# Will this change to a Trainium2 kernel pass its check?

The kernel runs 3 model parts in a row (tinystar, lstm, stablelm) on the 8 cores of one Trainium2 chip. It is written with Tile and Bass and kept as a source tree under src/, which a build step joins into one file. The check builds it, runs it in the instruction-level simulator with the race detector on, and compares the outputs with a reference. The source before the change passes.

## The change

~~~diff
--- a/src/common/stream.py
+++ b/src/common/stream.py
@@ -1,5 +1,6 @@
 RING = 10
 RUN, LONG = 512, 1536
+PAUSE = 600
 def split(out, in_, n):
     return [(out[:, i:i + n], in_[:, i:i + n]) for i in range(0, out.shape[1], n)]
 class Load:
@@ -33,6 +34,9 @@
         self.loads, self.sent = [], 0
     def add(self, loads):
         self.loads += loads
+    def behind(self, s, lane, n):
+        s.sp.wait(lane, n)
+        self.lanes.nc.sync.nop(cycle_cnt=PAUSE)
     def pump(self, s, n=1):
         for load in self.loads[self.sent:self.sent + n]:
             lane = self.rings[self.sent % RING]
--- a/src/duet.py
+++ b/src/duet.py
@@ -90,22 +90,22 @@
         low, high, y0, y1 = (0, 1), (2, 3), list(self.outputs.y0.values()), self.outputs.y1
         return (
             (self.second_drive, self.pump(3), self.drive(1, low), self.warm(2), self.turn(6)),
-            (self.drive(1, high), self.own_inputs, self.pump(2), self.drive(2, low), self.own_rows(0), self.first_rows(0), self.warm(4, 7), self.decode.prepare,
+            (self.drive(1, high), self.own_inputs, self.pump(3), self.drive(2, low), self.own_rows(0), self.first_rows(0), self.warm(4, 7), self.decode.prepare,
              self.turn(6)),
             (self.pump(2), self.drive(2, high), self.drive(3, low + high), self.fold(2)),
-            (self.pump(2), self.turned, self.qkv(0), self.qkv(1), self.own_rows(2), self.stored(*y0[:2])),
-            (self.own_columns, self.pump(4), self.rotate, self.own_rows(3), self.queries, self.scores(0), self.rows(0), self.scores(1)),
-            (self.pump(3), self.scores(2), self.qkv(2), self.rows(1), self.weigh(0), self.scores(3), self.weigh(1), self.rows(2), self.spread(0),
-             self.stored(*y0[2:4])),
-            (self.pump(1), self.mixed(0), self.rows(3), self.spread(1), self.weigh(2), self.mixed(1), self.weigh(3), self.spread(2), self.own_rows(4)),
-            (self.taken(0), self.finished(0), self.mixed(2), self.spread(3), self.own_rows(5), self.mixed(3), self.stored(*y0[4:], *y1[:2])),
+            (self.pump(3), self.turned, self.qkv(0), self.qkv(1), self.stored(*y0[:2])),
+            (self.own_columns, self.pump(3), self.rotate, self.qkv(2), self.queries, self.scores(0), self.rows(0)),
+            (self.pump(3), self.scores(1), self.own_rows(2), self.weigh(0), self.scores(2), self.rows(1), self.spread(0), self.weigh(1), self.stored(*y0[2:4])),
+            (self.pump(2), self.scores(3), self.rows(2), self.mixed(0), self.rows(3), self.weigh(2), self.spread(1), self.own_rows(3)),
+            (self.mixed(1), self.taken(0), self.finished(0), self.weigh(3), self.spread(2), self.mixed(2), self.spread(3), self.mixed(3), self.own_rows(4, 5),
+             self.stored(*y0[4:], y1[0])),
         )
     def sends(self):
         ls, sl, out = self.ls, self.sl, self.outputs
         first = lambda n, *rows: [lambda: self.exchange.to_first(*(out.rows(ls, i) for i in rows), kept=[out.tokens(ls, n)])]
         store = lambda *ns: [lambda: out.store_tokens(*ns)]
-        behind = (first(0), first(1), [], first(2) + store(0, 1), first(3, 0), first(4) + store(2, 3), first(5, 1),
-                  store(4, 5) + [lambda i=i: out.store_rows(i) for i in range(2)])
+        behind = (first(0), first(1), [], first(2) + store(0, 1), first(3, 0), first(4) + store(2, 3), first(5),
+                  store(4, 5) + [lambda: out.store_rows(0)])
         return [([lambda: self.exchange.gather(sl.x[:], ls.first[:])] if n == 2 else [], b) for n, b in enumerate(behind)]
     def run(self, outputs):
         self.outputs = outputs
@@ -115,7 +115,7 @@
             start.start_state(s, arena, c, ls)
             c.table(s, Act.Exp)
         for n, (pieces, sends) in enumerate(zip(self.pieces(), self.sends())):
-            steps.run(lanes, arena, c, ls, n, self.exchange, pieces, sends, ahead.get(n, {}))
+            steps.run(lanes, arena, c, ls, n, self.stream, self.exchange, pieces, sends, ahead.get(n, {}))
             if n == 2:
                 with Section(lanes, "statistics") as s:
                     heads.statistics(s, sl)
@@ -130,11 +130,11 @@
             self.exchange.gather(sl.mixall[half][:].rearrange("p r u b -> p r (u b)"), sl.mixt[half][:].rearrange("p u b -> p (u b)"))
         output.run(lanes, arena, sl, 0)
         output.run(lanes, arena, sl, 1)
-        rows = [outputs.rows(ls, i) for i in (2, 3)]
+        rows = [outputs.rows(ls, i) for i in (1, 2, 3)]
         last = [(sl.y2all[half][part], sl.y2[half][part], lambda r, half=half, part=part: sl.y2all[half][part, r, :], range(8))
                 for half, part in enumerate((slice(0, 64), slice(64, 128)))]
-        self.exchange.to_first(rows[0], last[0], rows[1], last[1], settle=ls.y0[:])
-        for i in (2, 3):
+        self.exchange.to_first(*rows[:2], last[0], rows[2], last[1], settle=ls.y0[:])
+        for i in (1, 2, 3):
             outputs.store_rows(i)
         for half in range(2):
             outputs.store_last(sl.y2all[half], half)
--- a/src/lstm/steps.py
+++ b/src/lstm/steps.py
@@ -1,6 +1,6 @@
 from src.common.order import Section
 from src.lstm import cell
-def run(lanes, arena, c, p, n, exchange, pieces, sends, ahead):
+def run(lanes, arena, c, p, n, stream, exchange, pieces, sends, ahead):
     i, t = divmod(n, 2)
     with Section(lanes, f"step{n}") as s:
         s.early(s.pe, arena.pairs[cell.PAIR[i]])
@@ -21,8 +21,7 @@
         s.give(p.w_back.name, s.pe)
         s.done(s.pe, p.w_back, state, arena.pairs[cell.PAIR[i]])
         s.stated = s.dve.n
-        s.sp.wait(s.dve, s.stated)
-        lanes.nc.sync.nop(cycle_cnt=600)
+        stream.behind(s, s.dve, s.stated)
         for piece in pieces:
             piece(s)
     for send in sends[0]:
--- a/src/schedule.py
+++ b/src/schedule.py
@@ -24,15 +24,15 @@
     slots = ts.slots.tensors
     for i, load in enumerate(values[12:]):
         load.over(sl.keys[i])
-    for i, slot in ((0, 5), (2, 2), (4, 3), (6, 4)):
+    for i, slot in ((0, 1), (2, 2), (4, 3), (6, 4)):
         for load in values[i:i + 2]:
             load.over(slots[slot])
     w_back, w_in, h0a, h0b, c0, b_in, b_out, w_own = lstm_load.loads(ins, c, ls)
-    for slot, loads in ((0, w_q), (1, w_k), (6, (c0, *w_v))):
+    for slot, loads in ((0, w_q), (5, w_k), (6, (c0, *w_v))):
         for load in loads:
             load.over(slots[slot])
-    return [*first, *second[:3], w_back, w_in, h0a, h0b, b_in, b_out, w_own, *second[3:], c0, *values[:2], *keys[:12], *w_q, *keys[12:15], *w_v, *w_k,
-            keys[15], *values[2:12], *w_o, *values[12:]]
+    return [*first, *second[:3], w_back, w_in, h0a, h0b, b_in, b_out, w_own, *second[3:], c0, *w_k, *keys[:12], *w_q, *keys[12:15], *w_v,
+            keys[15], *values[:12], w_o[0], *values[12:], w_o[1]]
 def run(tc, ins, outs):
     nc = tc.nc
     arena, lanes = Arena(nc), Lanes(tc, DMAS)
--- a/src/stablelm/plan.py
+++ b/src/stablelm/plan.py
@@ -2,7 +2,7 @@
 from src.common.norm import STATS
 from src.stablelm.config import BATCH, CHUNK, GROUPS, HALF, HEADS, KT, OWN, PER, ROT, RUN
 KB = 1024
-VALUES = (("ring", 45 * KB), ("ring", 18 * KB), ("ring", 27 * KB), ("ring", 36 * KB), ("raw", 0), ("ring", 0), ("keys", 0), ("keys", 8 * KB))
+VALUES = (("ring", 9 * KB), ("ring", 18 * KB), ("ring", 27 * KB), ("ring", 36 * KB), ("raw", 0), ("ring", 0), ("keys", 0), ("keys", 8 * KB))
 class Plan:
     def __init__(self, arena):
         const = arena.region("const", skip=14 * KB + 512)
@@ -16,8 +16,8 @@
         self.stack = const.take("sl_stack", [P, OWN // HEADS], BF16)
         self.place = const.take("sl_place", [P, PER], F32)
         self.quarter = const.take("sl_quarter", [P, GROUPS], F32)
-        self.w = [arena.region("ring", skip=skip * KB).take(f"sl_w{n}", [P, KT, OWN], BF16) for n, skip in (("q", 0), ("k", 9), ("v", 54))]
-        self.w_o = arena.region("ring", skip=9 * KB).take("sl_w_o", [P, KT, OWN], BF16)
+        self.w = [arena.region("ring", skip=skip * KB).take(f"sl_w{n}", [P, KT, OWN], BF16) for n, skip in (("q", 0), ("k", 45), ("v", 54))]
+        self.w_o = arena.region("ring", skip=45 * KB).take("sl_w_o", [P, KT, OWN], BF16)
         keys = arena.region("keys")
         self.keys = [keys.take(f"sl_k{i}", [P, CHUNK, P, 2], BF16) for i in range(BATCH // CHUNK)]
         keys = arena.region("keys", skip=P)
--- a/src/tinystar/layers.py
+++ b/src/tinystar/layers.py
@@ -1,16 +1,16 @@
 from src.tinystar import attend, ffn, project, start
 from src.tinystar.config import LAYERS
 def run(lanes, arena, c, p, stream, exchange, ins, vectors, y, beside):
-    gap = start.run(lanes, arena, c, p, stream, ins, *vectors, beside.vectors)
+    gap = start.run(lanes, arena, c, p, stream, ins, *vectors)
     for l in range(LAYERS):
         project.run(lanes, arena, c, p, l, stream, ((5, 0), (2, 3))[l])
         exchange.gather(p.kvall[l][:], p.kv[:])
         if l == 0:
-            start.later(lanes, arena, c, p, gap)
+            start.later(lanes, arena, c, p, gap, beside.vectors)
         attend.run(lanes, arena, c, p, l, stream, (10, 12)[l])
         if l == 0:
             start.second_vectors(lanes, arena, c, p, beside.columns)
             ffn.run(lanes, arena, c, p, l, stream, exchange, (1, 1, 0), lambda s: attend.clear(s, p))
         else:
-            ffn.run(lanes, arena, c, p, l, stream, exchange, (2, 5, 2), beside.hidden, y, beside.wait, beside.hand_over)
+            ffn.run(lanes, arena, c, p, l, stream, exchange, (2, 5, 0), beside.hidden, y, beside.wait, beside.hand_over)
 
--- a/src/tinystar/project.py
+++ b/src/tinystar/project.py
@@ -68,7 +68,7 @@
         tiles = normed(s, arena, c, p, l, G_A, B_A, x, columns)
         s.done(s.dve, p.mv, p.xn, x)
         keys_values(s, arena, p, l, tiles)
-        s.sp.wait(s.dve, s.dve.n)
+        stream.behind(s, s.dve, s.dve.n)
         stream.pump(s, loads[0])
         s.done(s.pe, p.xn, c.ident)
         w = p.slots.take()
--- a/src/tinystar/start.py
+++ b/src/tinystar/start.py
@@ -26,7 +26,7 @@
     s.done(s.dve, gap, p.mask, c.core)
     s.done(s.act, p.maskt, arena.pairs[3])
     s.done(s.pe, arena.pairs[3])
-def run(lanes, arena, c, p, stream, ins, vectors, others, more):
+def run(lanes, arena, c, p, stream, ins, vectors, others):
     nc = lanes.nc
     gap = arena.region("act", skip=36 * 1024).take("gap", [P, 2 * P], F32)
     gaps(nc, gap)
@@ -46,11 +46,11 @@
         load.other_vectors(s, ins, p, 0, others)
         load.first_vectors(s, ins, p, 1, others)
         load.other_vectors(s, ins, p, 1, others)
-        more(s)
     return gap
-def later(lanes, arena, c, p, gap):
+def later(lanes, arena, c, p, gap, more):
     with Section(lanes, "masks") as s:
         masks(s, arena, c, p, gap)
+        more(s)
         s.done(s.pe, p.mask, c.ident)
 def second_vectors(lanes, arena, c, p, more):
     with Section(lanes, "vectors") as s:
~~~

## Review

The diff moves sl_w_k, sl_w_o and values[0:2] within the ring region and reorders the load stream. This look reads src/stablelm/plan.py, whose lines the diff changes, to find which tiles lie at which ring offsets.

~~~text
$ cat -n src/stablelm/plan.py | sed -n '1,75p'
1	from src.common.types import BF16, F32, P
2	from src.common.norm import STATS
3	from src.stablelm.config import BATCH, CHUNK, GROUPS, HALF, HEADS, KT, OWN, PER, ROT, RUN
4	KB = 1024
5	VALUES = (("ring", 45 * KB), ("ring", 18 * KB), ("ring", 27 * KB), ("ring", 36 * KB), ("raw", 0), ("ring", 0), ("keys", 0), ("keys", 8 * KB))
6	class Plan:
7	    def __init__(self, arena):
8	        const = arena.region("const", skip=14 * KB + 512)
9	        self.rows = const.take("sl_rows", [2 * KT, P], BF16)
10	        self.gain = const.take("sl_gain", [P, KT], F32)
11	        self.shift = const.take("sl_shift", [P, KT], BF16)
12	        self.shifted = const.take("sl_shifted", [P, 6], F32)
13	        self.bias = const.take("sl_bias", [P, 3 * OWN], BF16)
14	        self.cs16 = const.take("sl_cs16", [P, 4, ROT], BF16)
15	        self.cs = const.take("sl_cs", [P, 4, ROT], F32)
16	        self.stack = const.take("sl_stack", [P, OWN // HEADS], BF16)
17	        self.place = const.take("sl_place", [P, PER], F32)
18	        self.quarter = const.take("sl_quarter", [P, GROUPS], F32)
19	        self.w = [arena.region("ring", skip=skip * KB).take(f"sl_w{n}", [P, KT, OWN], BF16) for n, skip in (("q", 0), ("k", 9), ("v", 54))]
20	        self.w_o = arena.region("ring", skip=9 * KB).take("sl_w_o", [P, KT, OWN], BF16)
21	        keys = arena.region("keys")
22	        self.keys = [keys.take(f"sl_k{i}", [P, CHUNK, P, 2], BF16) for i in range(BATCH // CHUNK)]
23	        keys = arena.region("keys", skip=P)
24	        self.raw = [keys.take(f"sl_raw{i}", [P, CHUNK, RUN], BF16) for i in range(BATCH // CHUNK)]
25	        places = [(name, skip + at) for name, skip in VALUES for at in (0, 4 * KB)]
26	        self.values = [arena.region(name, skip=skip).take(f"sl_v{i}", [P, CHUNK, RUN], BF16) for i, (name, skip) in enumerate(places)]
27	        early = arena.region("act")
28	        self.x = early.take("sl_x", [P, 8, P // 2 + STATS], F32)
29	        self.xown = early.take("sl_xown", [P, OWN], BF16)
30	        self.mv = early.take("sl_mv", [P, 2], F32)
31	        self.rstd = early.take("sl_rstd", [P, 1], F32)
32	        self.stat = early.take("sl_stat", [P, 8, GROUPS], F32)
33	        self.ht = arena.region("act", skip=26112).take("sl_ht", [P, KT // 2, P], BF16)
34	        early = arena.region("act", skip=26112 + 4 * KB)
35	        self.qkv = early.take("sl_qkv", [P, 3 * OWN], F32)
36	        self.rot = early.take("sl_rot", [P, 2, 8 * 2 * ROT], F32)
37	        self.qd = early.take("sl_qd", [P, OWN], BF16)
38	        self.qx = early.take("sl_qx", [P, 2, HEADS, BATCH], BF16)
39	        assert early.at <= arena.region("act", skip=36 * KB).at
40	        late = arena.region("act", skip=8 * KB)
41	        self.y2all = [late.take(f"sl_y2all{i}", [P, 8, OWN], BF16) for i in range(2)]
42	        self.xn = arena.region("act", skip=43904).take("sl_xn", [P, HALF], BF16)
43	        dead = arena.region("const", skip=2 * KB)
44	        self.scores = dead.take("sl_scores", [P, GROUPS, P], F32)
45	        self.back = dead.take("sl_back", [P, GROUPS, P], BF16)
46	        self.weights = dead.take("sl_weights", [P, GROUPS, P], BF16)
47	        self.px = [dead.take(f"sl_px{g}", [P, 2, 8, PER], BF16) for g in range(GROUPS)]
48	        self.conv = dead.take("sl_conv", [P, 2, P], F32)
49	        assert dead.at <= arena.region("const", skip=11 * KB).at
50	        late = arena.region("act", skip=16 * KB)
51	        self.m1 = late.take("sl_m1", [P, HEADS, P], BF16)
52	        self.mix32 = late.take("sl_mix32", [P, OWN], F32)
53	        self.mixb = late.take("sl_mixb", [P, OWN], BF16)
54	        self.mixt = [late.take(f"sl_mixt{i}", [P, 2, P // 2], BF16) for i in range(2)]
55	        self.y2 = [late.take(f"sl_y2{i}", [P, OWN], BF16) for i in range(2)]
56	        late = arena.region("act", skip=3 * KB)
57	        self.mixall = [late.take(f"sl_mixall{i}", [P, 8, 2, P // 2], BF16) for i in range(2)]
~~~

The lines, from before the change, show values[0:2] from ring offset 45 KB, sl_w_k and sl_w_o at 9 KB, and values[10:12] from ring offset 0 with sl_w_q; the diff puts values[0:2] at 9 KB and sl_w_k with sl_w_o at 45 KB. They do not show the slots. The src/schedule.py hunk orders the loads: which predecessors does over name for each, and in which order are they sent?

~~~text
$ cat -n src/schedule.py | sed -n '1,80p'
1	from src.common.arena import Arena
2	from src.common.consts import Consts
3	from src.common.exchange import Exchange
4	from src.common.order import Lanes
5	from src.common.stream import RING, Stream, split
6	from src.duet import Duet, Early
7	from src.outputs import Outputs
8	from src.lstm import load as lstm_load
9	from src.lstm.config import STEPS
10	from src.lstm.plan import Plan as LstmPlan
11	from src.stablelm import load as stablelm_load
12	from src.stablelm.keys import Keys
13	from src.stablelm.plan import Plan as StablelmPlan
14	from src.tinystar import layers as tinystar
15	from src.tinystar import load as tinystar_load
16	from src.tinystar.plan import Plan as TinystarPlan
17	SENDS = 2 + 2 * 2 + 2 + STEPS + 6 + 1 + STEPS // 2 + 2 + 2 + 1
18	DMAS = RING + 5
19	def all_loads(ins, c, ts, ls, sl):
20	    first, second = tinystar_load.loads(ins, ts, 0), tinystar_load.loads(ins, ts, 1)
21	    keys = stablelm_load.cache(sl.raw, ins["stablelm_k_past"], lambda out, src: split(out, src, 4))
22	    values = stablelm_load.cache(sl.values, ins["stablelm_v_past"], lambda out, src: split(out, src, 4))
23	    w_q, w_k, w_v, w_o = stablelm_load.weights(ins, sl)
24	    slots = ts.slots.tensors
25	    for i, load in enumerate(values[12:]):
26	        load.over(sl.keys[i])
27	    for i, slot in ((0, 5), (2, 2), (4, 3), (6, 4)):
28	        for load in values[i:i + 2]:
29	            load.over(slots[slot])
30	    w_back, w_in, h0a, h0b, c0, b_in, b_out, w_own = lstm_load.loads(ins, c, ls)
31	    for slot, loads in ((0, w_q), (1, w_k), (6, (c0, *w_v))):
32	        for load in loads:
33	            load.over(slots[slot])
34	    return [*first, *second[:3], w_back, w_in, h0a, h0b, b_in, b_out, w_own, *second[3:], c0, *values[:2], *keys[:12], *w_q, *keys[12:15], *w_v, *w_k,
35	            keys[15], *values[2:12], *w_o, *values[12:]]
36	def run(tc, ins, outs):
37	    nc = tc.nc
38	    arena, lanes = Arena(nc), Lanes(tc, DMAS)
39	    ts, ls, sl = TinystarPlan(arena), LstmPlan(arena), StablelmPlan(arena)
40	    stream = Stream(lanes)
41	    def first(s, c):
42	        tinystar_load.first(s, ins, c, ts, lanes.dma())
43	    c = Consts(lanes, arena, first, (*ts.rows, ls.b_out, sl.bias))
44	    outputs = Outputs(nc, outs, c.pid)
45	    stream.add(all_loads(ins, c, ts, ls, sl))
46	    keys, vectors = Keys(sl), [lanes.dma() for _ in range(2)]
47	    buffers = [*(t[:] for t in (*ts.kvall, *ts.htx, ts.partx, *ls.xt, *ls.state, sl.x, *sl.mixall, *sl.y2all)), *outputs.buffers()]
48	    with Exchange(tc, SENDS, buffers) as exchange:
49	        tinystar.run(lanes, arena, c, ts, stream, exchange, ins, vectors, ls.y0, Early(lanes, arena, c, ls, sl, keys, ins, vectors[1]))
50	        Duet(lanes, arena, c, ls, sl, keys, stream, exchange).run(outputs)
~~~

The src/common/stream.py hunk shows RING = 10 and lanes, and the src/schedule.py hunk calls over. This look reads the whole file: how does a load wait for its predecessor, and for which semaphore and count?

~~~text
$ cat -n src/common/stream.py | sed -n '1,75p'
1	RING = 10
2	RUN, LONG = 512, 1536
3	def split(out, in_, n):
4	    return [(out[:, i:i + n], in_[:, i:i + n]) for i in range(0, out.shape[1], n)]
5	class Load:
6	    def __init__(self, tensor, *copies, run=None):
7	        self.tensor, self.copies, self.names, self.run = tensor, copies, [tensor.name], run
8	    def over(self, *tensors):
9	        self.names += [t.name for t in tensors]
10	        return self
11	class Slots:
12	    def __init__(self, tensors):
13	        self.tensors, self.put, self.got = tensors, 0, 0
14	    def free(self, s, *tensors):
15	        s.hand(s.pe, *tensors)
16	        for t in tensors:
17	            s.give(t.name, s.pe)
18	    def load(self, view, run=RUN):
19	        self.put += 1
20	        t = self.tensors[(self.put - 1) % len(self.tensors)]
21	        return Load(t, *split(t[:], view, 1 if run == RUN else 2), run=run)
22	    def halves(self, low, high, run=RUN):
23	        load, n = self.load(low), 1 if run == RUN else 2
24	        half = load.tensor.shape[0] // 2
25	        return Load(load.tensor, *split(load.tensor[0:half], low, n), *split(load.tensor[half:], high, n), run=run)
26	    def take(self):
27	        self.got += 1
28	        return self.tensors[(self.got - 1) % len(self.tensors)]
29	class Stream:
30	    def __init__(self, lanes):
31	        self.lanes = lanes
32	        self.rings = [lanes.dma() for i in range(RING)]
33	        self.loads, self.sent = [], 0
34	    def add(self, loads):
35	        self.loads += loads
36	    def pump(self, s, n=1):
37	        for load in self.loads[self.sent:self.sent + n]:
38	            lane = self.rings[self.sent % RING]
39	            s.sp.wait(lane, lane.n)
40	            s.claim(s.sp, *load.names)
41	            for out, in_ in load.copies:
42	                s.load(lane, out, in_, run=load.run)
43	            s.hand(lane, load.tensor)
44	            s.arrivals.setdefault(load.tensor.name, []).append((lane, lane.n))
45	            self.sent += 1
~~~

With the diff applied, schedule.py orders values[0:2] over slot 1 and w_k over slot 5; stream.py claims every name of a load on s.sp, then hands the load's tensor on the lane. What claim, hand, give, done, early and arrivals do is not shown. This look reads src/common/order.py, which the imports name: what releases a name, and is a missing release refused?

~~~text
$ cat -n src/common/order.py | sed -n '1,80p'
1	class Lane:
2	    def __init__(self, engine, sem):
3	        self.engine, self.sem, self.n, self.seen = engine, sem, 0, {}
4	    def mark(self, inst, by=1):
5	        inst.then_inc(self.sem, by)
6	        self.n += by
7	        return self.n
8	    def wait(self, other, n):
9	        if n > self.seen.get(other, 0):
10	            self.engine.wait_ge(other.sem, n)
11	            self.seen[other] = n
12	    def wait_self(self):
13	        self.wait(self, self.n)
14	class Lanes:
15	    def __init__(self, tc, dmas):
16	        nc = tc.nc
17	        self.tc, self.nc = tc, nc
18	        self.spare = [tc.alloc_semaphore(f"dma{i}") for i in range(dmas)]
19	        self.pe = Lane(nc.tensor, tc.alloc_semaphore("lane_pe"))
20	        self.act = Lane(nc.scalar, tc.alloc_semaphore("lane_act"))
21	        self.dve = Lane(nc.vector, tc.alloc_semaphore("lane_dve"))
22	        self.pool = Lane(nc.gpsimd, tc.alloc_semaphore("lane_pool"))
23	        self.sp = Lane(nc.sync, None)
24	        self.dmas = []
25	    def dma(self):
26	        lane = Lane(None, self.spare.pop(0))
27	        self.dmas.append(lane)
28	        return lane
29	class Section:
30	    def __init__(self, lanes, name):
31	        self.lanes, self.name, self.keys, self.credits, self.arrivals = lanes, name, {}, {}, {}
32	        self.ends, self.hands, self.banks = {}, [], {}
33	        self.pe, self.act, self.dve, self.pool, self.sp = lanes.pe, lanes.act, lanes.dve, lanes.pool, lanes.sp
34	    def _all(self):
35	        return [self.pe, self.act, self.dve, self.pool, self.sp, *self.lanes.dmas]
36	    def __enter__(self):
37	        for lane in self._all():
38	            lane.n, lane.seen = 0, {}
39	        self.guard = self.lanes.tc.tile_critical(name=self.name, done=self.keys)
40	        self.guard.__enter__()
41	        return self
42	    def done(self, lane, *tensors):
43	        self.banks.update({(lane, t.name): (lane.n, t) for t in tensors if t.name.startswith("banks")})
44	        self.ends.setdefault(lane, {}).update((t.name, t) for t in tensors if not t.name.startswith("banks"))
45	    def hand(self, lane, *tensors, skip=0):
46	        self.hands.append((lane, lane.n + skip, tensors))
47	    def alone(self, c, lane, *tensors):
48	        self.hand(lane, *tensors)
49	        lane.mark(lane.engine.copy(c.spark[:], c.minus_half[:]) if lane is self.act else lane.engine.engine_nop())
50	    def hold(self, lane, n, *tensors):
51	        self.hands.append((lane, n, tensors))
52	        self.early(self.sp, *tensors)
53	    def early(self, lane, *tensors):
54	        lane.engine.clobber_nop([lane.engine.lower_ap(t[:]) for t in tensors])
55	    def give(self, what, lane, n=None):
56	        self.credits.setdefault(what, []).append((lane, lane.n if n is None else n))
57	    def claim(self, lane, *what):
58	        for one in what:
59	            for other, n in self.credits.pop(one, ()):
60	                lane.wait(other, n)
61	    def arrived(self, lane, tensor):
62	        for dma, n in self.arrivals.get(tensor.name, ()):
63	            lane.wait(dma, n)
64	    def load(self, lane, out, in_, *tensors, engine=None, run=None):
65	        cap = {"max_dma_last_dim": run} if run else {}
66	        n = lane.mark((engine or self.lanes.nc.sync).dma_start(out=out, in_=in_, **cap), 16)
67	        if tensors:
68	            self.done(lane, *tensors)
69	        return n
70	    def __exit__(self, *args):
71	        if args[0] is None:
72	            for (lane, _), (n, bank) in self.banks.items():
73	                self.keys.setdefault((lane.sem, n), []).append(bank[:])
74	            for lane, n, tensors in self.hands:
75	                self.keys.setdefault((lane.sem, min(n, lane.n)), []).extend(t[:] for t in tensors)
76	            for lane in self._all():
77	                if lane.n:
78	                    self.keys.setdefault((lane.sem, lane.n), []).extend(t[:] for t in self.ends.get(lane, {}).values())
79	        return self.guard.__exit__(*args)
~~~

This look follows the names sl.w, w_o, values, slots and pump out of the diff through src/: where are those tiles declared, ordered over one another, used, released, and how many loads does each place pump?

~~~text
$ grep -rnE '\.w_o\b|sl\.w\b|\.over\(|sl\.values|sl_v|\.w\[|slots\.(take|free)|Slots\(|\.pump\(|\.region\("(ring|raw)"' src
src/duet.py:32:            self.stream.pump(s, n)
src/duet.py:92:            (self.second_drive, self.pump(3), self.drive(1, low), self.warm(2), self.turn(6)),
src/duet.py:93:            (self.drive(1, high), self.own_inputs, self.pump(2), self.drive(2, low), self.own_rows(0), self.first_rows(0), self.warm(4, 7), self.decode.prepare,
src/duet.py:95:            (self.pump(2), self.drive(2, high), self.drive(3, low + high), self.fold(2)),
src/duet.py:96:            (self.pump(2), self.turned, self.qkv(0), self.qkv(1), self.own_rows(2), self.stored(*y0[:2])),
src/duet.py:97:            (self.own_columns, self.pump(4), self.rotate, self.own_rows(3), self.queries, self.scores(0), self.rows(0), self.scores(1)),
src/duet.py:98:            (self.pump(3), self.scores(2), self.qkv(2), self.rows(1), self.weigh(0), self.scores(3), self.weigh(1), self.rows(2), self.spread(0),
src/duet.py:100:            (self.pump(1), self.mixed(0), self.rows(3), self.spread(1), self.weigh(2), self.mixed(1), self.weigh(3), self.spread(2), self.own_rows(4)),
src/tinystar/start.py:35:        stream.pump(s, 1)
src/tinystar/start.py:37:        stream.pump(s, 1)
src/tinystar/project.py:72:        stream.pump(s, loads[0])
src/tinystar/project.py:74:        w = p.slots.take()
src/tinystar/project.py:80:        p.slots.free(s, w)
src/tinystar/project.py:81:        stream.pump(s, loads[1])
src/tinystar/plan.py:46:        ring = arena.region("ring")
src/tinystar/plan.py:47:        self.slots = Slots([ring.take(f"ts_w{i}", [P, 6, D], BF16) for i in range(7)])
src/tinystar/ffn.py:60:            p.slots.free(s, weights[g - 1])
src/tinystar/ffn.py:76:        w_o = p.slots.take()
src/tinystar/ffn.py:80:        p.slots.free(s, w_o)
src/tinystar/ffn.py:81:        stream.pump(s, loads[0])
src/tinystar/ffn.py:84:    ups, downs = ([p.slots.take() for _ in range(BLOCKS)] for _ in range(2))
src/tinystar/ffn.py:107:        stream.pump(s, loads[1])
src/tinystar/ffn.py:114:        stream.pump(s, loads[2])
src/tinystar/ffn.py:124:        p.slots.free(s, *downs)
src/tinystar/attend.py:135:        stream.pump(s, loads)
src/schedule.py:22:    values = stablelm_load.cache(sl.values, ins["stablelm_v_past"], lambda out, src: split(out, src, 4))
src/schedule.py:26:        load.over(sl.keys[i])
src/schedule.py:29:            load.over(slots[slot])
src/schedule.py:33:            load.over(slots[slot])
src/lstm/plan.py:30:        raw = arena.region("raw")
src/lstm/plan.py:35:        late = arena.region("ring", skip=62 * 1024)
src/stablelm/output.py:11:            last = nc.tensor.matmul(ps, lhsT=p.mixall[half][:, k // 2, k % 2, :], rhs=p.w_o[:, k, :], start=k == 0, stop=k == KT - 1)
src/stablelm/output.py:15:        s.done(s.pe, p.w_o, p.mixall[half], pair)
src/stablelm/plan.py:19:        self.w = [arena.region("ring", skip=skip * KB).take(f"sl_w{n}", [P, KT, OWN], BF16) for n, skip in (("q", 0), ("k", 9), ("v", 54))]
src/stablelm/plan.py:20:        self.w_o = arena.region("ring", skip=9 * KB).take("sl_w_o", [P, KT, OWN], BF16)
src/stablelm/plan.py:26:        self.values = [arena.region(name, skip=skip).take(f"sl_v{i}", [P, CHUNK, RUN], BF16) for i, (name, skip) in enumerate(places)]
src/stablelm/load.py:41:    return [[Load(t, *split(t[:, ks], view(name, ks), 4)) for ks in halves] for t, name in zip((*p.w, p.w_o), "qkvo")]
src/stablelm/heads.py:24:    nc, w = s.lanes.nc, p.w[n]
src/stablelm/heads.py:43:    nc, w = s.lanes.nc, p.w[n]
src/stablelm/heads.py:59:            nc.tensor.matmul(ps, lhsT=p.ht[:, k, :], rhs=p.w[n][:, k, :], start=k == 0, stop=False)
(42 lines in all)
~~~

order.py shows that credits and arrivals live for one section and that a claim without a credit waits for nothing. The grep printed another ring user at src/lstm/plan.py:35 and pump in src/duet.py:32. The duet hunk moves pieces between sections: what does each piece call?

~~~text
$ cat -n src/duet.py | sed -n '10,89p'
10	        self.arena, self.c, self.ls, self.sl, self.keys, self.ins, self.lane = arena, c, ls, sl, keys, ins, vectors
11	    def vectors(self, s):
12	        load.small(s, self.ins, self.sl, self.lane)
13	    def columns(self, s):
14	        load.columns(s, self.arena, self.c, self.sl, 4)
15	    def hidden(self, s):
16	        self.keys.turn(s, 20)
17	    def wait(self, s):
18	        heads.shift(s, self.arena, self.c, self.sl, 0, 4)
19	        heads.fold(s, self.sl, 0)
20	    def hand_over(self, s, ready):
21	        start.turned(s, self.arena, self.c, self.ls, ready)
22	class Duet:
23	    def __init__(self, lanes, arena, c, ls, sl, keys, stream, exchange):
24	        self.lanes, self.arena, self.c, self.ls, self.sl, self.stream, self.exchange = lanes, arena, c, ls, sl, stream, exchange
25	        self.keys, self.decode, self.own = keys, attend.Decode(lanes.nc, arena, c, sl), lanes.dma()
26	    def turn(self, n):
27	        return lambda s: self.keys.turn(s, n)
28	    def pump(self, n, behind=False):
29	        def piece(s):
30	            if behind:
31	                s.sp.wait(s.dve, s.dve.n)
32	            self.stream.pump(s, n)
33	        return piece
34	    def drive(self, i, quarters, step=(0, 1)):
35	        return lambda s: cell.drive(s, self.arena, self.ls, i, quarters, step)
36	    def second_drive(self, s):
37	        self.drive(0, range(4), (1,))(s)
38	    def shift(self, s):
39	        for n in (1, 2):
40	            heads.shift(s, self.arena, self.c, self.sl, n, 3 + n)
41	    def fold(self, n):
42	        return lambda s: heads.fold(s, self.sl, n)
43	    def warm(self, n, bank=5):
44	        def piece(s):
45	            warm(s, self.arena, bank, self.c.ident[:], self.ls.w_back[:, 0, :], n)
46	            s.done(s.pe, self.c.ident)
47	        return piece
48	    def stored(self, *tensors):
49	        return lambda s: s.hold(s.dve, s.stated, *tensors)
50	    def own_inputs(self, s):
51	        project.own_columns(s, self.c, self.ls, s.dve)
52	    def own_rows(self, *steps):
53	        def piece(s):
54	            for n in steps:
55	                project.rows(s, self.arena, self.c, self.ls, n, 7, s.act)
56	        return piece
57	    def first_rows(self, n):
58	        return lambda s: project.first_rows(s, self.arena, self.ls, n, 6)
59	    def own_columns(self, s):
60	        load.own_input(s, self.c, self.sl, self.own)
61	    def qkv(self, part):
62	        return lambda s: heads.project(s, self.arena, self.c, self.sl, part)
63	    def rotate(self, s):
64	        heads.rotate(s, self.sl)
65	    def queries(self, s):
66	        heads.spread(s, self.arena, self.c, self.sl, self.decode)
67	    def scores(self, g):
68	        return lambda s: self.decode.scores(s, g)
69	    def rows(self, *groups):
70	        return lambda s: self.decode.rows(s, *groups)
71	    def weigh(self, g):
72	        return lambda s: self.decode.weigh(s, g)
73	    def spread(self, g):
74	        return lambda s: self.decode.spread(s, g)
75	    def mixed(self, g):
76	        return lambda s: self.decode.mix(s, g)
77	    def taken(self, half):
78	        def piece(s):
79	            self.decode.take(s, 2 * half)
80	            self.decode.take(s, 2 * half + 1)
81	            self.decode.new_weights(s, half)
82	        return piece
83	    def finished(self, half):
84	        return lambda s: self.decode.finish(s, half)
85	    def ahead(self):
86	        return {0: {FORGET: (self.shift, self.fold(1))}, 2: {FORGET: (self.own_rows(1),), IN: (self.first_rows(1),)}}
87	    def turned(self, s):
88	        heads.turned(s, self.arena, self.c, self.sl)
89	    def pieces(self):
~~~

Line 35 of src/lstm/plan.py, printed by the grep, places tiles from ring offset 62 KB and line 30 places others in raw, where values[8:10] lie. Which tiles share bytes with values and weights whose load index moved?

~~~text
$ cat -n src/lstm/plan.py | sed -n '1,50p'
1	from src.common.types import BF16, F32, P
2	from src.common.norm import STATS
3	from src.lstm.config import AHEAD, FT, HID, KT, PER, SEQS, STEPS
4	class Plan:
5	    def inputs(self, n, k):
6	        src = self.xt[0] if n == 0 else self.xt[1]
7	        return src[:].rearrange("p r (n f b) -> p n f r b", f=FT, b=PER)[:, max(n - 1, 0), k]
8	    def __init__(self, arena):
9	        early = arena.region("act", skip=3072)
10	        self.xt = [early.take(f"ls_xt{i}", [P, 8, n * FT * PER], BF16) for i, n in enumerate(AHEAD)]
11	        act = arena.region("act", skip=12 * 1024)
12	        self.state = [act.take(f"ls_state{i}", [P, KT, SEQS], BF16) for i in range(STEPS)]
13	        h0t = act.at
14	        self.h0t = act.take("ls_h0t", [P, KT, SEQS], BF16)
15	        self.xown = arena.place("ls_xown", [P, STEPS, SEQS], BF16, h0t)
16	        act = arena.region("act", skip=36 * 1024)
17	        self.send = [act.take(f"ls_send{i}", [P, SEQS], BF16) for i in range(2)]
18	        self.cell = [act.take(f"ls_cell{i}", [P, SEQS], F32) for i in range(2)]
19	        self.gate = act.take("ls_gate", [P, 4, SEQS], F32)
20	        self.prod = act.take("ls_prod", [P, 2, SEQS], F32)
21	        self.xsend = act.take("ls_xsend", [P, STEPS, FT, PER], BF16)
22	        self.y1 = [act.take(f"ls_y1{i}", [SEQS, 2, P], BF16) for i in range(4)]
23	        self.y0 = arena.region("act", skip=46080).take("y0", [P, FT * P], BF16)
24	        const = arena.region("const", skip=11 * 1024)
25	        self.w_own = const.take("ls_w_own", [P, KT, P], BF16)
26	        self.b_out = const.take("ls_b_out", [P, P], BF16)
27	        self.b_in = const.take("ls_b_in", [4, P], BF16)
28	        self.b_gate = const.take("ls_b_gate", [P, 4], F32)
29	        self.natural = const.take("ls_natural", [SEQS, SEQS], BF16)
30	        raw = arena.region("raw")
31	        self.w_in = raw.take("ls_w_in", [P, KT, 4 * P], BF16)
32	        self.w_back = raw.take("ls_w_back", [P, KT, 4 * P], BF16)
33	        keys = arena.region("keys", skip=60 * 1024 + P)
34	        self.h0 = [keys.take(f"ls_h0{i}", [SEQS, HID // 2], BF16) for i in range(2)]
35	        late = arena.region("ring", skip=62 * 1024)
36	        self.c0 = late.take("ls_c0", [SEQS, P], BF16)
37	        self.first = late.take("ls_first", [P, P // 2 + STATS], F32)
~~~

Order of the pieces per step is known from the duet hunk. This look reads src/stablelm/attend.py, likely the home of the mixed pieces: which values and PSUM does each one read, wait for and release?

~~~text
$ cat -n src/stablelm/attend.py | sed -n '78,155p'
78	        src = p.back[:, g, :].rearrange("p (r s b) -> p r s b", r=2, s=2)
79	        out = p.px[g][:].rearrange("p r (h s) b -> p h r s b", s=2)
80	        s.act.wait(s.dve, s.dve.n)
81	        for h in range(HEADS):
82	            rows = slice(h * PER, (h + 1) * PER)
83	            moves.copy(s, s.dve if h < 2 else s.act, out[rows, h], src[rows])
84	        for lane in (s.act, s.dve):
85	            self.note(s, lane, "spread", g)
86	            s.done(lane, p.stat, p.weights, p.back, p.px[g])
87	    def mix(self, s, g):
88	        nc, p, bank = self.nc, self.p, MIX[g]
89	        s.claim(s.pe, bank)
90	        self.follow(s, s.pe, "spread", g)
91	        ps = self.arena.bank(bank)[:, 0:8 * PER]
92	        for b in range(g * PER, (g + 1) * PER):
93	            values, at = p.values[b // CHUNK], b % PER * 8
94	            s.arrived(s.pe, values)
95	            for pair in range(2):
96	                last = nc.tensor.matmul(ps[:, at:at + 8], lhsT=values[:, b % CHUNK, pair * P:(pair + 1) * P], rhs=p.px[g][:, pair, :, b % PER],
97	                                        start=at == 0 and pair == 0, stop=b % PER == PER - 1 and pair == 1, skip_group_check=True)
98	        s.pe.mark(last)
99	        self.note(s, s.pe, "mixed", g)
100	        s.done(s.pe, p.px[g], self.arena.pairs[bank // 2], *p.values[PARTS * g:PARTS * (g + 1)])
101	    def take(self, s, g):
102	        p, pair = self.p, self.arena.pairs[MIX[g] // 2]
103	        src = self.arena.bank(MIX[g])[:, 0:8 * PER].rearrange("p (b h s) -> p s h b", h=HEADS, s=2)
104	        for t, lane in enumerate((s.act, s.dve)):
105	            rows = slice(t * E, (t + 1) * E)
106	            self.follow(s, lane, "mixed", g)
107	            moves.copy(s, lane, p.m1[rows, :, g * PER:(g + 1) * PER], src[rows, t])
108	            self.note(s, lane, "taken", g)
109	            s.give(MIX[g], lane)
110	            s.done(lane, p.m1, pair)
111	    def new_weights(self, s, half):
112	        rows = slice(half * 64, half * 64 + 64)
113	        for g in (2 * half, 2 * half + 1):
114	            self.follow(s, s.dve, "spread", g)
115	        s.dve.wait_self()
116	        s.claim(s.pe, 6)
117	        s.give(6, s.dve, regroup(s, self.p, self.arena.bank(6), self.p.stat[:, 5, :], self.p.stat[:, 6, :], half, rows))
118	    def finish(self, s, half):
119	        nc, p = self.nc, self.p
120	        rows = slice(half * 64, half * 64 + 64)
121	        for g in (2 * half, 2 * half + 1):
122	            self.follow(s, s.pe, "taken", g)
123	        s.claim(s.pe, 2 + half)
124	        ps = self.arena.bank(2 + half)[rows, 0:OWN]
125	        for h in range(HEADS):
126	            last = nc.tensor.matmul(ps[:, h * E:(h + 1) * E], lhsT=p.m1[:, h, rows], rhs=p.stack[:], start=h == 0, stop=h == 3, skip_group_check=True)
127	        n = s.pe.mark(last)
128	        s.done(s.pe, self.arena.pairs[1])
129	        heads = lambda t: t.rearrange("p (h e) -> p h e", e=E)
130	        new = heads(p.qkv[rows, 2 * OWN:])
131	        s.claim(s.dve, "qkv")
132	        s.dve.wait_self()
133	        s.dve.mark(nc.vector.tensor_tensor(heads(p.mix32[rows, :]), new, p.stat[rows, 6, :].unsqueeze(2).to_broadcast([64, HEADS, E]), Alu.mult))
134	        s.dve.wait_self()
135	        s.dve.wait(s.pe, n)
136	        n = s.dve.mark(nc.vector.tensor_tensor(p.mixb[rows, :], p.mix32[rows, :], ps, Alu.add))
137	        s.done(s.dve, self.arena.pairs[1])
138	        s.claim(s.pe, 7)
139	        s.pe.wait(s.dve, n)
140	        out = self.arena.bank16(7)[:, 0:P]
141	        n = moves.turn(s, self.c, out, [p.mixb[rows, u * P:(u + 1) * P] for u in range(2)], rows)
142	        s.give(7, s.dve, moves.copy_after(s, s.dve, p.mixt[half][:].rearrange("p u b -> p (u b)"), out, (s.pe, n)))
143	        s.done(s.pe, p.m1, p.stack, p.mixb, self.c.ident, self.arena.pairs[3])
144	        s.alone(self.c, s.dve, p.mixt[half])
145	        s.done(s.dve, p.mix32, p.mixb, p.stat, p.qkv, self.arena.pairs[3])
~~~

take writes p.m1 and finish writes mix32 and mixb, from act 16 KB; ls_state starts at act 12 KB and ls_h0t and ls_xown follow. Open hazard: taken(0) now precedes own_rows(4, 5) in step 7. Which tiles does project.rows, named by src/duet.py:55, read per index, and what does it release?

~~~text
$ cat -n src/lstm/project.py | sed -n '1,60p'
1	import concourse.bass as bass
2	from src.common import moves
3	from src.common.norm import beside, features
4	from src.common.types import P
5	from src.lstm.config import AHEAD, FT, KT, PER, SEQS
6	FIRST = (slice(0, SEQS), slice(SEQS, P))
7	def own_columns(s, c, p, lane):
8	    copy = s.lanes.nc.scalar.copy if lane is s.act else s.lanes.nc.vector.tensor_copy
9	    for i, n in enumerate(AHEAD):
10	        src = p.xt[i][:].rearrange("p r (n f b) -> p n f r b", f=FT, b=PER)[:, :, bass.ds(c.pid % FT, 1)]
11	        out = p.xown[:, i:i + n, :].rearrange("p n (f r b) -> p n f r b", f=1, r=8)
12	        lane.mark(copy(out, src))
13	    lane.mark(copy(p.natural[:].rearrange("p (b r) -> p r b", r=8), c.ident[0:SEQS, 0:SEQS].rearrange("p (r b) -> p r b", r=8)))
14	    s.give(p.xown.name, lane)
15	    s.hand(lane, p.xown, p.natural)
16	    s.done(lane, c.ident, *p.xt)
17	def rows(s, arena, c, p, n, bank, lane):
18	    nc, i, t = s.lanes.nc, *divmod(n, 2)
19	    ps = arena.bank(bank)[0:SEQS, 0:P]
20	    s.claim(s.pe, bank, p.xown.name)
21	    for k in range(KT):
22	        nc.tensor.matmul(ps, lhsT=p.state[n][:, k, :], rhs=p.w_own[:, k, :], start=k == 0, stop=False)
23	    nc.tensor.matmul(ps, lhsT=p.xown[:, n, :], rhs=c.ident[:], start=False, stop=False)
24	    k = s.pe.mark(nc.tensor.matmul(ps, lhsT=c.ones[:, 0:SEQS], rhs=p.b_out[:], start=False, stop=True))
25	    s.done(s.pe, p.w_own, p.state[n], p.xown, p.b_out, c.ident, c.ones, arena.pairs[bank // 2])
26	    k = moves.copy_after(s, lane, p.y1[i][:, t, :], ps, (s.pe, k))
27	    s.give(bank, lane, k)
28	    s.give(("rows", n), lane, k)
29	    s.hand(lane, p.y1[i])
30	    s.done(lane, arena.pairs[bank // 2])
31	def first_rows(s, arena, p, n, bank):
32	    nc, part = s.lanes.nc, FIRST[n]
33	    ps = arena.bank(bank)[part, 0:P]
34	    s.claim(s.pe, bank, ("rows", n))
35	    n = s.pe.mark(nc.tensor.matmul(ps, lhsT=p.natural[:, 0:part.stop - part.start], rhs=p.y1[0][:, n, :], start=True, stop=True))
36	    out = p.first[part, :]
37	    s.give(bank, s.dve, moves.copy_after(s, s.dve, features(out), ps, (s.pe, n)))
38	    s.dve.wait_self()
39	    s.dve.mark(nc.vector.bn_stats(beside(out), features(out)))
40	    s.hand(s.pe, p.y1[0])
41	    s.done(s.pe, p.natural, arena.pairs[bank // 2])
42	    s.hand(s.dve, p.first)
43	    s.done(s.dve, arena.pairs[bank // 2])
~~~

Byte offsets need the values of KT, SEQS, STEPS, HEADS, OWN and the bank tables. The plans import KT, SEQS, STEPS, HEADS and OWN from config files. This look greps constants over src/: what is each value, and does ls_state or ls_xown extend past act 16 KB into sl_m1?

~~~text
$ grep -rnE '^(from src.*config|[A-Z][A-Z_]*(, [A-Z_]+)* =)' src
src/main.py:2:EIGHT = ("core_a", "core_b", "hbm")
src/duet.py:6:from src.lstm.config import FORGET, IN
src/outputs.py:2:from src.lstm.config import SEQS, STEPS
src/outputs.py:3:from src.tinystar.config import D
src/outputs.py:4:TOKENS = ((0, 1), (2, 3), (4,), (5,), (6,), (7,))
src/tinystar/layers.py:2:from src.tinystar.config import LAYERS
src/tinystar/config.py:1:LAYERS = 2
src/tinystar/config.py:2:TOKENS, D, HEADS, E, FFN = 1024, 768, 12, 64, 3072
src/tinystar/config.py:3:KT = D // 128
src/tinystar/config.py:4:UT = FFN // 2 // 128
src/tinystar/config.py:5:BLOCKS = UT // KT
src/tinystar/config.py:6:EPS = 1e-5
src/tinystar/config.py:7:SCALE = 0.125
src/tinystar/config.py:8:NEG = -1e30
src/tinystar/config.py:9:JT = 8
src/tinystar/config.py:10:PARTS = (slice(0, 512), slice(512, D))
src/tinystar/config.py:11:GROUPS, PER = 3, 4
src/tinystar/config.py:12:ROWS = 32
src/tinystar/config.py:13:G_A, B_A, G_M, B_M, B_UP, B_Q, B_KV = 0, 6, 12, 18, 24, 36, 48
src/tinystar/config.py:14:VECTORS = 49
src/tinystar/start.py:6:from src.tinystar.config import E, EPS, NEG, PARTS, ROWS
src/tinystar/project.py:6:from src.tinystar.config import B_A, B_KV, B_Q, E, G_A, KT, PARTS, PER, ROWS, SCALE
src/tinystar/project.py:7:Q_BANKS = (4, 5, 1, 2, 3, 6)
src/tinystar/plan.py:3:from src.tinystar.config import B_Q, D, E, G_M, GROUPS, JT, KT, LAYERS, UT, VECTORS
src/tinystar/ffn.py:5:from src.tinystar.config import B_M, B_UP, BLOCKS, D, EPS, G_M, KT, PARTS, UT
src/tinystar/ffn.py:7:UP_BANKS = (4, 5, 0, 1, 4, 5)
src/tinystar/attend.py:5:from src.tinystar.config import E, GROUPS, JT, PER, ROWS, upper
src/tinystar/attend.py:6:FIRST = {3: 0, 2: 6, 1: 2, 0: 2}
src/tinystar/attend.py:7:LATER = {3: 0, 1: 2, 2: 0, 0: 2}
src/tinystar/attend.py:8:UNITS = ((6, 7), (4, 5), (3,), (2,), (1,), (0,))
src/tinystar/load.py:4:from src.tinystar.config import B_A, B_KV, B_M, B_Q, B_UP, BLOCKS, D, E, G_A, G_M, HEADS, KT, SCALE
src/schedule.py:9:from src.lstm.config import STEPS
src/schedule.py:17:SENDS = 2 + 2 * 2 + 2 + STEPS + 6 + 1 + STEPS // 2 + 2 + 2 + 1
src/schedule.py:18:DMAS = RING + 5
src/common/norm.py:4:STATS = 6
src/common/arena.py:2:KB = 1024
src/common/arena.py:3:SIZES = {F32: 4, BF16: 2, U8: 1}
src/common/arena.py:4:REGIONS = {
src/common/arena.py:11:END = 160 * KB + 47616 + 128
src/common/stream.py:1:RING = 10
(86 lines in all)
~~~

project.rows reads state[n] and xown and runs on PE bank 7; it gives back bank 7. The constants grep was cut before src/lstm/config.py, so the overlap with m1 stays open. This look greps src/lstm for them: what are the sizes, and who reads state?

~~~text
$ grep -rnE '^[A-Z][A-Z_0-9, ]* = |project\.rows|state\[|give\(|claim\(|p\.c0|mixed|xown|h0t' src/lstm
src/lstm/config.py:1:STEPS, SEQS, HID = 8, 96, 1024
src/lstm/config.py:2:KT = HID // 128
src/lstm/config.py:3:FT = 6
src/lstm/config.py:4:FIRST_I, PER = 32, 12
src/lstm/config.py:5:IN, FORGET, CELL, OUT = range(4)
src/lstm/config.py:6:AHEAD = (1, STEPS - 1)
src/lstm/start.py:29:    moves.copy_after(s, s.dve, by_core(p.h0t[:]), natural(ps[:, 0:KT * SEQS]), (s.pe, n))
src/lstm/start.py:30:    s.hand(s.dve, p.h0t)
src/lstm/start.py:32:    nc.tensor.transpose(ps[:, 0:SEQS], p.c0[:], c.ident[0:SEQS, 0:SEQS])
src/lstm/start.py:38:    s.done(s.pe, *p.h0, p.c0, p.b_in, c.ident, arena.pairs[2])
src/lstm/project.py:6:FIRST = (slice(0, SEQS), slice(SEQS, P))
src/lstm/project.py:11:        out = p.xown[:, i:i + n, :].rearrange("p n (f r b) -> p n f r b", f=1, r=8)
src/lstm/project.py:14:    s.give(p.xown.name, lane)
src/lstm/project.py:15:    s.hand(lane, p.xown, p.natural)
src/lstm/project.py:20:    s.claim(s.pe, bank, p.xown.name)
src/lstm/project.py:22:        nc.tensor.matmul(ps, lhsT=p.state[n][:, k, :], rhs=p.w_own[:, k, :], start=k == 0, stop=False)
src/lstm/project.py:23:    nc.tensor.matmul(ps, lhsT=p.xown[:, n, :], rhs=c.ident[:], start=False, stop=False)
src/lstm/project.py:25:    s.done(s.pe, p.w_own, p.state[n], p.xown, p.b_out, c.ident, c.ones, arena.pairs[bank // 2])
src/lstm/project.py:27:    s.give(bank, lane, k)
src/lstm/project.py:28:    s.give(("rows", n), lane, k)
src/lstm/project.py:34:    s.claim(s.pe, bank, ("rows", n))
src/lstm/project.py:37:    s.give(bank, s.dve, moves.copy_after(s, s.dve, features(out), ps, (s.pe, n)))
src/lstm/cell.py:3:PAIR = (0, 1, 0, 2)
src/lstm/cell.py:4:ORDER = (FORGET, IN, CELL, OUT)
src/lstm/cell.py:16:    s.claim(s.pe, ("gates", PAIR[i]))
src/lstm/cell.py:27:        last = s.lanes.nc.tensor.matmul(gate(arena, i, t, q), lhsT=p.w_back[:, k, q * P:(q + 1) * P], rhs=state[:, k, :],
src/lstm/cell.py:48:    s.give(("gates", PAIR[i]), s.act)
src/lstm/plan.py:13:        h0t = act.at
src/lstm/plan.py:14:        self.h0t = act.take("ls_h0t", [P, KT, SEQS], BF16)
src/lstm/plan.py:15:        self.xown = arena.place("ls_xown", [P, STEPS, SEQS], BF16, h0t)
src/lstm/steps.py:9:        state = p.state[n - 1] if n else p.h0t
src/lstm/steps.py:21:        s.give(p.w_back.name, s.pe)
src/lstm/steps.py:30:    exchange.gather(p.state[n][:], p.send[t][:])
src/lstm/load.py:17:    return [gate_columns(c.pid, p.w_back, ins["lstm_w_back"]), gate_columns(c.pid, p.w_in, ins["lstm_w_in"]), *h0, Load(p.c0, (p.c0[:], c0)),
~~~

After qkv(2) moves to step 4 and w_k moves to 45 KB, what gives and claims keys and banks, and where is MIX set?

~~~text
$ grep -rnE '^[A-Z][A-Z_0-9, ]* = |give\(|claim\(|self\.note|follow\(|def |project\.rows' src/stablelm
src/stablelm/config.py:1:BATCH, D, HEADS, E, PAST = 128, 2048, 4, 64, 128
src/stablelm/config.py:2:HALF = D // 2
src/stablelm/config.py:3:KT = D // 128
src/stablelm/config.py:4:OWN = HEADS * E
src/stablelm/config.py:5:RUN = 4 * E
src/stablelm/config.py:6:GROUPS, PER = 4, 32
src/stablelm/config.py:7:CHUNK = 8
src/stablelm/config.py:8:PARTS = PER // CHUNK
src/stablelm/config.py:9:ROT = 8
src/stablelm/config.py:10:EPS = 1e-6
src/stablelm/config.py:11:SCALE = 0.125
src/stablelm/output.py:4:def run(lanes, arena, p, half):
src/stablelm/plan.py:4:KB = 1024
src/stablelm/plan.py:5:VALUES = (("ring", 45 * KB), ("ring", 18 * KB), ("ring", 27 * KB), ("ring", 36 * KB), ("raw", 0), ("ring", 0), ("keys", 0), ("keys", 8 * KB))
src/stablelm/plan.py:7:    def __init__(self, arena):
src/stablelm/attend.py:5:SCORES = MIX = (2, 3, 0, 1)
src/stablelm/attend.py:7:    def __init__(self, nc, arena, c, p):
src/stablelm/attend.py:10:    def note(self, s, lane, *key):
src/stablelm/attend.py:12:    def follow(self, s, lane, *key):
src/stablelm/attend.py:15:    def prepare(self, s):
src/stablelm/attend.py:21:    def scores(self, s, g):
src/stablelm/attend.py:23:        s.claim(s.pe, bank, ("gates", bank // 2))
src/stablelm/attend.py:26:            s.claim(s.pe, ("turned", keys.name))
src/stablelm/attend.py:27:        self.follow(s, s.pe, "queries")
src/stablelm/attend.py:34:        self.note(s, s.pe, "scored", g)
src/stablelm/attend.py:36:            s.give(keys.name, s.pe)
src/stablelm/attend.py:38:    def turned_scores(self, g):
src/stablelm/attend.py:40:    def rows(self, s, *groups):
src/stablelm/attend.py:43:            self.follow(s, s.act, "scored", g)
src/stablelm/attend.py:49:            self.note(s, s.pe, "rows", g)
src/stablelm/attend.py:51:    def weigh(self, s, g):
src/stablelm/attend.py:54:        self.follow(s, s.dve, "rows", g)
src/stablelm/attend.py:61:        s.give(SCORES[g], s.act)
src/stablelm/attend.py:62:        self.note(s, s.act, "weighed", g)
src/stablelm/attend.py:65:    def spread(self, s, g):
src/stablelm/attend.py:68:        self.follow(s, s.dve, "weighed", g)
src/stablelm/attend.py:85:            self.note(s, lane, "spread", g)
src/stablelm/attend.py:87:    def mix(self, s, g):
src/stablelm/attend.py:89:        s.claim(s.pe, bank)
src/stablelm/attend.py:90:        self.follow(s, s.pe, "spread", g)
(92 lines in all)
~~~

The grep over src/lstm gave SEQS 96, KT 8 and STEPS 8, so one ls_state takes 1536 bytes. From act 12 KB, state[4] holds 18432 to 19968, which mixb and mixt[0] share. The stablelm listing was cut after line 90 of attend.py, so some claims stay unseen. Does own_rows(4) behind finished(0) read foreign bytes?

## Verdict

1. The diff moves own_rows(4) from step 6 to step 7, behind taken(0) and finished(0).
2. src/lstm/plan.py:11-12 with SEQS = 96, KT = 8: state[4] starts at 12288 + 4 * 1536 = 18432 and ends at 19968. src/stablelm/plan.py:50-54: m1 starts at 16384, mix32 at 17408, mixb at 18432, mixt[0] at 18944 (to 19200). Both lie inside state[4].
3. Before, own_rows(4) read state[4] in step 6, a section ahead of finish(0). state[5], 19968 to 21504, meets y2[1] and not mixb, so own_rows(5) in step 7 was safe.
4. Now src/stablelm/attend.py:136 writes mixb and line 142 writes mixt[0]; then src/lstm/project.py:22 reads state[4] in the same section. The accesses are ordered: PE waits for mixb at line 139, and project.py:20 claims bank 7, which line 142 gives after the mixt[0] copy. So it is likely no race; the bytes belong to other tensors when read.
5. own_rows(2) and own_rows(3) move to steps 5 and 6, still ahead of the writes of step 7.
6. Ring moves: w_k and w_o go to 45 KB, values[0:2] to 9 KB, with over() names changed to match. The pumps of the diff balance: duet plus two, ffn minus two. Release of w_k and w_q before their overwrite and the bank claims were not fully read and stay open.
7. Step 4 weighs most: a bad read, with wrong values the second likely report.

Forecast: bad read.

## The check

~~~text
tile_stack_tinystar_lstm_stablelm.py: 35 modules, 1794 lines
E   concourse.bass_interp.WorkerFailure: Worker process crashed during simulation: 1 (exit code 1), 2 (exit code 1), 3 (exit code 1), 4 (exit code 1), 5 (exit code 1), 6 (exit code 1), 7 (exit code 1), 8 (exit code 1)
E   Worker 1 raised RuntimeError: Attempt to read data for sbuf tensor timed_kernel/ls_state4_150 (id: 63) accessed memory that's potentially conflicting with
E     - timed_kernel/sl_mixb_264 (debug: Some(OpDebugInfo(OpDebugInfoData { op_name: None, tensorizer_id: None, filename: Some("tile_stack_tinystar_lstm_stablelm.py"), lineno: Some(40), bass_funcname: Some("common_arena__Arena.place"), kernel_name: Some("test_tile_stack_tinystar_lstm_stablelm:timed_kernel"), 
E    [len(self.mem_ids) = 191]
E   caused by RuntimeError: in instruction I-5084: OpDebugInfo(OpDebugInfoData { op_name: None, tensorizer_id: None, filename: Some("tile_stack_tinystar_lstm_stablelm.py"), lineno: Some(415), bass_funcname: Some("lstm_project__rows"), kernel_name: Some("test_tile_stack_tinystar_lstm_stablelm:timed_kernel"), 
E   (The other workers' errors are in this exception's `raised`, and on stderr.)
1 failed
~~~

## Finding the cause

The check stopped at the read of ls_state4 in project.rows, over bytes last written through sl_mixb, as the verdict's step 4 has it. One remedy is to move own_rows(4) ahead of finished(0). These lines are of src/duet.py: where do steps 6 and 7 now stand?

~~~text
$ cat -n src/duet.py | sed -n '89,145p'
89	    def pieces(self):
90	        low, high, y0, y1 = (0, 1), (2, 3), list(self.outputs.y0.values()), self.outputs.y1
91	        return (
92	            (self.second_drive, self.pump(3), self.drive(1, low), self.warm(2), self.turn(6)),
93	            (self.drive(1, high), self.own_inputs, self.pump(3), self.drive(2, low), self.own_rows(0), self.first_rows(0), self.warm(4, 7), self.decode.prepare,
94	             self.turn(6)),
95	            (self.pump(2), self.drive(2, high), self.drive(3, low + high), self.fold(2)),
96	            (self.pump(3), self.turned, self.qkv(0), self.qkv(1), self.stored(*y0[:2])),
97	            (self.own_columns, self.pump(3), self.rotate, self.qkv(2), self.queries, self.scores(0), self.rows(0)),
98	            (self.pump(3), self.scores(1), self.own_rows(2), self.weigh(0), self.scores(2), self.rows(1), self.spread(0), self.weigh(1), self.stored(*y0[2:4])),
99	            (self.pump(2), self.scores(3), self.rows(2), self.mixed(0), self.rows(3), self.weigh(2), self.spread(1), self.own_rows(3)),
100	            (self.mixed(1), self.taken(0), self.finished(0), self.weigh(3), self.spread(2), self.mixed(2), self.spread(3), self.mixed(3), self.own_rows(4, 5),
101	             self.stored(*y0[4:], y1[0])),
102	        )
103	    def sends(self):
104	        ls, sl, out = self.ls, self.sl, self.outputs
105	        first = lambda n, *rows: [lambda: self.exchange.to_first(*(out.rows(ls, i) for i in rows), kept=[out.tokens(ls, n)])]
106	        store = lambda *ns: [lambda: out.store_tokens(*ns)]
107	        behind = (first(0), first(1), [], first(2) + store(0, 1), first(3, 0), first(4) + store(2, 3), first(5),
108	                  store(4, 5) + [lambda: out.store_rows(0)])
109	        return [([lambda: self.exchange.gather(sl.x[:], ls.first[:])] if n == 2 else [], b) for n, b in enumerate(behind)]
110	    def run(self, outputs):
111	        self.outputs = outputs
112	        lanes, arena, c, ls, sl, ahead = self.lanes, self.arena, self.c, self.ls, self.sl, self.ahead()
113	        start.send_inputs(ls, self.exchange)
114	        with Section(lanes, "start_state") as s:
115	            start.start_state(s, arena, c, ls)
116	            c.table(s, Act.Exp)
117	        for n, (pieces, sends) in enumerate(zip(self.pieces(), self.sends())):
118	            steps.run(lanes, arena, c, ls, n, self.stream, self.exchange, pieces, sends, ahead.get(n, {}))
119	            if n == 2:
120	                with Section(lanes, "statistics") as s:
121	                    heads.statistics(s, sl)
122	                norm.power(lanes, c, sl, self.exchange.cc.last_trigger)
123	                with Section(lanes, "centre") as s:
124	                    heads.centre(s, sl)
125	        with Section(lanes, "mix") as s:
126	            self.taken(1)(s)
127	            self.finished(1)(s)
128	            self.own_rows(6, 7)(s)
129	        for half in range(2):
130	            self.exchange.gather(sl.mixall[half][:].rearrange("p r u b -> p r (u b)"), sl.mixt[half][:].rearrange("p u b -> p (u b)"))
131	        output.run(lanes, arena, sl, 0)
132	        output.run(lanes, arena, sl, 1)
133	        rows = [outputs.rows(ls, i) for i in (1, 2, 3)]
134	        last = [(sl.y2all[half][part], sl.y2[half][part], lambda r, half=half, part=part: sl.y2all[half][part, r, :], range(8))
135	                for half, part in enumerate((slice(0, 64), slice(64, 128)))]
136	        self.exchange.to_first(*rows[:2], last[0], rows[2], last[1], settle=ls.y0[:])
137	        for i in (1, 2, 3):
138	            outputs.store_rows(i)
139	        for half in range(2):
140	            outputs.store_last(sl.y2all[half], half)
~~~

Lines 99 and 100 of src/duet.py show own_rows(3) ending step 6 and own_rows(4, 5) standing behind finished(0) in step 7. Does reading state[4] in step 6, one section ahead of the first write of mixb, remove the conflict and let the check run to its end?

The message names a read of ls_state4, in project.rows, over bytes last written through sl_mixb. With SEQS = 96 and KT = 8 a state takes 1536 bytes, so src/lstm/plan.py:11-12 puts state[4] at act 18432 to 19968; src/stablelm/plan.py:50-54 puts mixb at 18432 and mixt[0] at 18944. In step 7, finished(0) writes both (attend.py:136 and 142), and then own_rows(4, 5) at src/duet.py:100 reads state[4] through project.py:22. The change moved own_rows(4) there, out of step 6, where the read came a section ahead of the writes. state[5] starts at 19968, past mixt[1] and y2[0], so own_rows(5) may stay in step 7.

~~~diff
--- a/src/duet.py
+++ b/src/duet.py
@@ -96,8 +96,8 @@
             (self.pump(3), self.turned, self.qkv(0), self.qkv(1), self.stored(*y0[:2])),
             (self.own_columns, self.pump(3), self.rotate, self.qkv(2), self.queries, self.scores(0), self.rows(0)),
             (self.pump(3), self.scores(1), self.own_rows(2), self.weigh(0), self.scores(2), self.rows(1), self.spread(0), self.weigh(1), self.stored(*y0[2:4])),
-            (self.pump(2), self.scores(3), self.rows(2), self.mixed(0), self.rows(3), self.weigh(2), self.spread(1), self.own_rows(3)),
-            (self.mixed(1), self.taken(0), self.finished(0), self.weigh(3), self.spread(2), self.mixed(2), self.spread(3), self.mixed(3), self.own_rows(4, 5),
+            (self.pump(2), self.scores(3), self.rows(2), self.mixed(0), self.rows(3), self.weigh(2), self.spread(1), self.own_rows(3, 4)),
+            (self.mixed(1), self.taken(0), self.finished(0), self.weigh(3), self.spread(2), self.mixed(2), self.spread(3), self.mixed(3), self.own_rows(5),
              self.stored(*y0[4:], y1[0])),
         )
     def sends(self):
~~~

The check likely passes: state[4] is read in step 6, before the step 7 section writes mixb and mixt[0], and rows 3 and 4 pass bank 7 on by its credit. The releases of the moved ring tiles were not all read, so a second fault there remains possible.

~~~text
tile_stack_tinystar_lstm_stablelm.py: 35 modules, 1794 lines
Relative error of output 0 in the simulator: 4.566e-03
Relative error of output 1 in the simulator: 4.889e-03
Relative error of output 2 in the simulator: 6.002e-03
1 passed
~~~

## Why

The change moved own_rows(4) in src/duet.py from step 6 to step 7, behind finished(0). By src/lstm/plan.py, ls_state4 holds bytes 18432 to 19968 of the act region; src/stablelm/plan.py places sl_mixb at 18432 and sl_mixt0 at 18944, both inside it. finished(0) writes both, and project.rows then reads ls_state4. The check stopped at that read and named sl_mixb. Moving only own_rows(4) back to step 6 made the check pass with the rest of the change in place; the runs do not isolate the share of sl_mixt0. In these runs the read of ls_state4 failed behind finished(0) in step 7 and held in step 6, while own_rows(5), whose ls_state5 starts at 19968, held behind finished(0).

Read before the verdict: src/stablelm/plan.py:1-75, src/schedule.py:1-80, src/common/stream.py:1-75, src/common/order.py:1-80, src/duet.py:10-89, src/lstm/plan.py:1-50, src/stablelm/attend.py:78-155, src/lstm/project.py:1-60.
